# Will this change to a Trainium2 kernel pass its check?

The kernel runs 3 model parts in a row (fnetl, yuan, dsdec) on the 8 cores of one Trainium2 chip. It is written with Tile and Bass and kept as a source tree under src/, which a build step joins into one file. The check builds it, runs it in the instruction-level simulator with the race detector on, and compares the outputs with a reference. The source before the change passes.

## The change

~~~diff
--- a/src/dsdec/stage_cache.py
+++ b/src/dsdec/stage_cache.py
@@ -3,7 +3,8 @@
 from src.common.layout import cols
 from src.dsdec.config import KC, TILES
 ALU, BF = mybir.AluOpType, mybir.dt.bfloat16
-def turn_tiles(kit, banks, jobs):
+FED_AFTER = 4
+def turn_tiles(kit, banks, jobs, **fed):
     nc, a, pe = kit.nc, kit.arena, kit.pe
     left = []
     for n, (dst, tiles, rows) in enumerate(jobs):
@@ -17,6 +18,8 @@
         line, engine = (kit.dve, nc.vector) if n % 2 else (kit.act, nc.scalar)
         copy = nc.vector.tensor_copy if n % 2 else nc.scalar.copy
         pe.hold(engine, pe.tick(ins))
+        if fed and n == FED_AFTER:
+            kit.stream.feed(**fed, after=(pe, pe.n))
         left.append((line, line.tick(copy(dst, out))))
 def turn(kit, b, banks):
     a, pe, act, dve = kit.arena, kit.pe, kit.act, kit.dve
@@ -37,7 +40,7 @@
         m3, cos = a["M3"][:64, 0:64], a["TURN3"][:64, 0:1]
         dve.tick(nc.vector.scalar_tensor_tensor(m3, a["CB"][:64, IDENT : IDENT + 64], cos, a["M3"][:64, 64:128], ALU.mult, ALU.add))
         jobs = [(a["WUKT"][:, h, :], [a["WUK"][:, k, 128 * h : 128 * h + 128] for k in range(KC)], 128) for h in range(2)]
-        turn_tiles(kit, range(7), jobs + sequence_jobs(kit, b))
+        turn_tiles(kit, range(7), jobs + sequence_jobs(kit, b), until="WU3:1")
         s.last()
         s.ends(pe, *a.get("WUK", "CB", f"LAT{b}", f"ROT{b}"))
         s.ends(act, *a.get("WUKT", f"LATT{b}", f"ROTT{b}"))
--- a/src/fnetl/stage_ffn.py
+++ b/src/fnetl/stage_ffn.py
@@ -70,6 +70,8 @@
         s.ends(dve, *a.get("TABF", "CB"))
         nc.scalar.preload_act_table(GELU)
         kit.stream.feed(until="CSN", after=(pe, 2))
+        pe.hold(nc.gpsimd, 2)
+        pool.tick(nc.gpsimd.nop())
         dve.hold(nc.tensor, bias_done)
         filled = up(kit, ODD, (0, 1, 2, 3))
         down(kit, s, ODD, (4, 5, 6, 7, 0, 1, 2, 3), filled)
--- a/src/schedule.py
+++ b/src/schedule.py
@@ -42,8 +42,11 @@
     stage_rows.partial(kit)
     exchange.send(to_partner(lambda rank: a["PS"][:, 1 - rank % 2], a["PX"][:]))
     stage_rows.run(kit)
-    exchange.send(*halves(kit, "X1B"))
-    stage_ffn.odd(kit)
+    with exchange.over(*a.get("IN0", "IN1")):
+        odd, even = halves(kit, "X1B")
+        exchange.send(odd)
+        stage_ffn.odd(kit)
+        exchange.send(even)
     with exchange.over(*a.get("SUM0", "GZ", "RATEZ", "SUME")):
         exchange.send(scatter(a["OUT0"][:], a["SUM0"][:]))
         stage_ffn.even_up(kit)
@@ -55,15 +58,21 @@
 def yuan(kit):
     a, exchange, send = kit.arena, kit.exchange, kit.exchange.send
     with exchange.over(*a.get("SUM0", "SUM1", "IN0", "IN1", "RATE")):
+        sums, inputs = [list(parts) for parts in (scatter_parts(kit), halves(kit, "H2T"))]
         stage_attention.run(kit)
-        send(*scatter_parts(kit))
+        exchange.start(sums[0])
+        exchange.arrive(block=True)
+        exchange.start(sums[1])
+        exchange.arrive()
         stage_norm.even(kit)
-        yuan_norm.run(kit)
-        exchange.start(*halves(kit, "H2T"), gather(a["LNR"][:, 80:120], a["RATE"][:]))
+        yuan_norm.first(kit)
+        exchange.start(inputs[0])
         stage_norm.even_scaled(kit)
         stage_cache.turn(kit, 2, (4, 7, 5, 6))
         stage_norm.rows(kit, 3)
-        exchange.arrive(1, block=True)
+        yuan_norm.second(kit)
+        exchange.start(inputs[1], gather(a["LNR"][:, 80:120], a["RATE"][:]))
+        exchange.arrive(1)
         yuan_ffn.first(kit)
         exchange.arrive()
     send(rows_to_root(kit, 0, a["Y0R"][:80, :], lambda rows: rows))
--- a/src/yuan/stage_ffn.py
+++ b/src/yuan/stage_ffn.py
@@ -24,9 +24,10 @@
 def first(kit):
     pe = kit.pe
     with kit.section("yuan_ffn_first") as s:
-        kit.pool.hold(kit.nc.sync, kit.pool.tick(kit.nc.gpsimd.nop()))
         for m in range(4):
             ins = products(kit, m, 0, 1)
+            if m == 0:
+                pe.hold(kit.nc.sync, pe.tick(ins))
         pe.hold(kit.nc.gpsimd, pe.tick(ins))
         kit.pool.tick(kit.nc.gpsimd.nop())
         s.last()
@@ -61,7 +62,6 @@
         s.ends(act, a["GT"])
         s.ends(dve, *a.get("GT", "RATE"))
         s.ends(pe, *a.get("IN0", "IN1", "GATE0", "UP0", "GATE1", "UP1"))
-        kit.stream.feed(until="WU3:1", after=(pe, full))
         nc.scalar.preload_act_table_set(norm.TABLES)
         def product(blocks, outs):
             for m, out in zip(blocks, outs):
--- a/src/yuan/stage_norm.py
+++ b/src/yuan/stage_norm.py
@@ -3,29 +3,35 @@
 from src.common.constants import LAST, vec
 from src.yuan.config import D, KZ, LATE, ROWS
 ACTF, ALU = mybir.ActivationFunctionType, mybir.AluOpType
-def run(kit):
+TOTAL = 2
+def half(kit, s, part):
+    nc, a, pe, act, dve = kit.nc, kit.arena, kit.pe, kit.act, kit.dve
+    fold.start(kit, part, a["ZR"][:])
+    full, m = fold.receive(kit, s, f"SUM{part}", part), slice(KZ * part, KZ * part + KZ)
+    bank = a.bank(part, 320).rearrange("p (m t) -> p m t", m=KZ)
+    pe.hold(nc.vector, full)
+    scaled = dve.tick(nc.vector.tensor_tensor(a[f"H2T{part}"][:], bank, norm.along(vec(kit, "yuan_g_m", KZ * part, KZ), ROWS), ALU.mult))
+    s.ends(dve, a[f"H2T{part}"])
+    dve.hold(nc.scalar, scaled)
+    squared = act.tick(nc.scalar.activation(a["SQ2"][:, m, :], bank, ACTF.Square))
+    act.hold(nc.vector, squared)
+    dve.tick(nc.vector.tensor_copy(a["X2"][:, m, :], bank))
+    act.hold(nc.tensor, squared)
+    return norm.column_sum(kit, a.bank(TOTAL, ROWS), a["SQ2"][:, m, :], first=part == 0, last=part == 1)
+def first(kit):
+    a, pe, act, dve = kit.arena, kit.pe, kit.act, kit.dve
+    with kit.section("yuan_norm_first") as s:
+        pe.tick(half(kit, s, 0))
+        s.last()
+        s.ends(pe, *a.get("ZR", "SQ2", "ONES_B", "CB"))
+        s.ends(act, a["SQ2"])
+        s.ends(dve, *a.get("X2", "VECB"))
+        s.ends_all(pe, act, dve)
+def second(kit):
     nc, a, pe, act, dve = kit.nc, kit.arena, kit.pe, kit.act, kit.dve
     with kit.section("yuan_norm") as s:
-        z, total = a["ZR"][:], a.bank(2, ROWS)
-        for part in range(2):
-            fold.start(kit, part, z)
-        full, scaled = [fold.receive(kit, s, f"SUM{part}", part) for part in range(2)], []
-        banks = [a.bank(part, 320).rearrange("p (m t) -> p m t", m=KZ) for part in range(2)]
-        for part, bank in enumerate(banks):
-            pe.hold(nc.vector, full[part])
-            gain = norm.along(vec(kit, "yuan_g_m", KZ * part, KZ), ROWS)
-            scaled.append(dve.tick(nc.vector.tensor_tensor(a[f"H2T{part}"][:], bank, gain, ALU.mult)))
-            s.ends(dve, a[f"H2T{part}"])
-        for part, bank in enumerate(banks):
-            m = slice(KZ * part, KZ * part + KZ)
-            dve.hold(nc.scalar, scaled[part])
-            squared = act.tick(nc.scalar.activation(a["SQ2"][:, m, :], bank, ACTF.Square))
-            act.hold(nc.vector, squared)
-            dve.tick(nc.vector.tensor_copy(a["X2"][:, m, :], bank))
-            act.hold(nc.tensor, squared)
-            ins = norm.column_sum(kit, total, a["SQ2"][:, m, :], first=part == 0, last=part == 1)
-        pe.hold(nc.scalar, pe.tick(ins))
-        norm.inverse_rms(kit, total, ROWS, D)
+        pe.hold(nc.scalar, pe.tick(half(kit, s, 1)))
+        norm.inverse_rms(kit, a.bank(TOTAL, ROWS), ROWS, D)
         s.ends(act, a["LNR"])
         nc.scalar.preload_act_table(ACTF.Silu)
         dve.chain()
~~~

## Review

The diff adds pe.hold(nc.gpsimd, 2) and a gpsimd nop after the feed until CSN in src/fnetl/stage_ffn.py, and splits the X1B send around stage_ffn.odd in src/schedule.py. From that hunk: which engine, line and count does pe.hold(nc.gpsimd, 2) use, and what stands ahead of it in the section?

~~~text
$ cat -n src/fnetl/stage_ffn.py | sed -n '1,80p'
1	from concourse import mybir
2	from src.common import constants, evacuate, norm
3	from src.common.constants import vec
4	from src.common.layout import cols
5	from src.fnetl.config import EVEN, HALF, KD, KF, ODD, ROWS, part_of
6	from src.yuan.prepare import FoldHalves
7	GELU, ALU = mybir.ActivationFunctionType.Gelu_apprx_tanh, mybir.AluOpType
8	ALL = 8 * HALF
9	BIAS_BANK = 7
10	EVEN_BANKS, AHEAD = (5, 6, 7, 0, 1, 2, 3, 4), 6
11	def residual(kit):
12	    nc, a, dve, pool = kit.nc, kit.arena, kit.dve, kit.pool
13	    both = a["STAT"][:, 0:KD]
14	    dve.hold(nc.gpsimd, dve.tick(nc.vector.tensor_tensor(both, vec(kit, "fnetl_b_a0"), vec(kit, "fnetl_b_m0down"), ALU.add)))
15	    for part in (ODD, EVEN):
16	        x, rate = a["X1R"][:, part], part_of(a["LNR"][:, 80 : 80 + ROWS], part)
17	        pool.tick(nc.gpsimd.tensor_tensor(x, part_of(a["CV"][:], part), norm.over(rate, KD), ALU.mult))
18	        pool.chain()
19	        pool.tick(nc.gpsimd.tensor_tensor(x, x, norm.along(both, HALF), ALU.add))
20	def bias_of(kit):
21	    return kit.arena["STAT"][:, KD : KD + KF]
22	def hidden_bias(kit):
23	    nc, a, pe, dve = kit.nc, kit.arena, kit.pe, kit.dve
24	    column, sums = vec(kit, "fnetl_b_a0"), a.bank(BIAS_BANK, KF)
25	    for m in range(KF):
26	        for k in range(KD):
27	            ins = nc.tensor.matmul(sums[:, m : m + 1], a["WU1"][:, k, cols(m)], column[:, k : k + 1], start=k == 0, stop=k == KD - 1)
28	    pe.hold(nc.vector, pe.tick(ins))
29	    return dve.tick(nc.vector.tensor_tensor(bias_of(kit), sums, vec(kit, "fnetl_b_m0up"), ALU.add))
30	def up(kit, part, banks, meanwhile=None):
31	    nc, a, pe, act = kit.nc, kit.arena, kit.pe, kit.act
32	    got, out = a[f"IN{part}"][:].rearrange("p r (k t) -> p r k t", k=KD), a["H1"][:, :, ALL * part : ALL * part + ALL]
33	    filled = []
34	    for m in range(KF):
35	        for k in range(KD):
36	            ins = nc.tensor.matmul(a.bank(banks[m], ALL), a["WU1"][:, k, cols(m)], got[:, :, k, :], start=k == 0, stop=k == KD - 1)
37	            if m == k == 0:
38	                pe.tick(ins)
39	        full = pe.tick(ins)
40	        if meanwhile:
41	            meanwhile(m)
42	        pe.hold(nc.scalar, full)
43	        filled.append(act.tick(nc.scalar.activation(out[:, m, :], a.bank(banks[m], ALL), GELU, bias=bias_of(kit)[:, m : m + 1])))
44	    return filled
45	def down_products(kit, part, blocks, outs, filled=None):
46	    nc, a = kit.nc, kit.arena
47	    hidden = a["H1"][:, :, ALL * part : ALL * part + ALL]
48	    for i, ks in enumerate((range(KF // 2), range(KF // 2, KF))):
49	        done = []
50	        if filled and blocks[0] == 0:
51	            kit.stream.hold(nc.tensor, f"WD1:{i}")
52	        for m, out in zip(blocks, outs):
53	            for k in ks:
54	                if filled and m == 0:
55	                    kit.act.hold(nc.tensor, filled[k])
56	                ins = nc.tensor.matmul(out, a["WD1"][:, k, cols(m)], hidden[:, k, :], start=k == 0, stop=k == KF - 1)
57	            done.append(ins)
58	    return done
59	def down(kit, s, part, banks, filled=None, made=0, meanwhile=None):
60	    def product(blocks, outs):
61	        return down_products(kit, part, blocks, outs, filled)
62	    evacuate.by_receiver(kit, s, KD, banks, product, per_part=KD, tokens=HALF, part=part, made=made, after_pair=meanwhile)
63	def odd(kit):
64	    nc, a, pe, act, dve, pool = kit.nc, kit.arena, kit.pe, kit.act, kit.dve, kit.pool
65	    with kit.section("fnetl_ffn") as s:
66	        residual(kit)
67	        s.ends(pool, a["X1R"])
68	        bias_done = hidden_bias(kit)
69	        constants.cast_tables_rest(kit)
70	        s.ends(dve, *a.get("TABF", "CB"))
71	        nc.scalar.preload_act_table(GELU)
72	        kit.stream.feed(until="CSN", after=(pe, 2))
73	        dve.hold(nc.tensor, bias_done)
74	        filled = up(kit, ODD, (0, 1, 2, 3))
75	        down(kit, s, ODD, (4, 5, 6, 7, 0, 1, 2, 3), filled)
76	        s.ends_all(pe, act, dve)
77	        s.last()
78	        s.ends(pool, *a.get("CV", "STAT", "LNR"))
79	        s.ends(pe, *a.get("IN0", "H1", "WU1", "WD1", "VECB"))
80	        s.ends(act, *a.get("H1", "STAT"))
~~~

Lines 37-38 and 28 showed that the first pe tick is the bias matmul and the second the first IN0 matmul, issued after the new gpsimd hold at count 2; line 14 puts gpsimd behind dve. From that hold: where are hold, tick, chain, ends, feed, over, start and arrive defined in src?

~~~text
$ grep -rnE 'def (hold|tick|chain|ends|ends_all|last|section|feed|over|start|arrive|send|receive|halves|scatter_parts|first|second|by_receiver|fed|column_sum|partial|inverse_rms)\b|^class ' src
src/schedule.py:30:def halves(kit, name):
src/schedule.py:32:def scatter_parts(kit):
src/common/evacuate.py:2:def by_receiver(kit, s, blocks, banks, product, *, per_part, tokens, part=0, made=0, after_pair=None, after_part=None):
src/common/norm.py:4:def over(ap, blocks):
src/common/norm.py:8:def column_sum(kit, total, src, *, first=True, last=True):
src/common/norm.py:13:def inverse_rms(kit, total, tokens, width, rows=128, place=None):
src/common/section.py:1:class Section:
src/common/section.py:13:    def ends(self, line, *tensors):
src/common/section.py:15:    def ends_all(self, *lines):
src/common/section.py:20:    def last(self):
src/common/kit.py:6:class Kit:
src/common/kit.py:19:    def section(self, name):
src/common/arena.py:5:class Arena:
src/common/lines.py:1:class Line:
src/common/lines.py:6:    def tick(self, instruction):
src/common/lines.py:10:    def hold(self, engine, count=None):
src/common/lines.py:12:    def chain(self):
src/common/stream.py:7:class Stream:
src/common/stream.py:22:    def feed(self, size=None, *, until=None, after=None):
src/common/stream.py:37:    def start(self, load):
src/common/stream.py:54:    def hold(self, engine, *keys):
src/common/fold.py:4:def start(kit, bank, residual):
src/common/fold.py:7:def receive(kit, s, place, bank, *, first=False, cols=slice(0, 320), last=True):
src/common/exchange.py:7:class Part(NamedTuple):
src/common/exchange.py:28:class Exchange:
src/common/exchange.py:32:    def over(self, *outs, rooted=False):
src/common/exchange.py:39:    def send(self, *parts):
src/common/exchange.py:49:    def start(self, *parts):
src/common/exchange.py:55:    def arrive(self, count=None, *, block=False):
src/build.py:43:class Module:
src/fnetl/stage_rows.py:8:def partial(kit):
src/dsdec/loads.py:18:def first(kit):
src/dsdec/stage_queries.py:8:class Queries:
src/dsdec/stage_queries.py:51:def first(kit):
src/yuan/project.py:8:class Projection:
src/yuan/stage_ffn.py:24:def first(kit):
src/yuan/prepare.py:5:class FoldHalves:
src/yuan/attend.py:12:class Head:
~~~

The list placed feed and hold in src/common/stream.py, over, send, start and arrive in src/common/exchange.py lines 32-55, and tick and hold in src/common/lines.py. Following the reordered exchange calls in the diff: which engine issues each part, which semaphore does arrive wait on, and what does block do in src/common/exchange.py?

~~~text
$ cat -n src/common/exchange.py | sed -n '1,80p'
1	from contextlib import contextmanager
2	from typing import NamedTuple
3	from concourse import bass, mybir
4	from concourse.libnrt import PhysicalAddress, get_dma_mask_from_physical, logical_to_physical_core_id
5	CORES = [list(range(8))]
6	ARMS = 128
7	class Part(NamedTuple):
8	    src: object
9	    dst: object
10	    form: dict
11	    slot: object = None
12	    own: bool = True
13	    pair: bool = False
14	    def direct(self):
15	        return self.pair or self.slot is not None
16	def gather(src, dst):
17	    return Part(src, dst, dict(repeat="R p f -> S p R f"))
18	def scatter(src, dst):
19	    return Part(src, dst, dict(rearrange="R p S f -> S p R f"))
20	def scatter_tokens(src, dst):
21	    return Part(src, dst, dict(rearrange="R (S b) c -> S (b R) c"))
22	def scatter_rows(src, dst):
23	    return Part(src, dst, dict(rearrange="R (S h) c -> S R h c"))
24	def to_root(src, dst, slot, own=True):
25	    return Part(src, dst, {}, slot, own)
26	def to_partner(src, dst):
27	    return Part(src, dst, {}, pair=True)
28	class Exchange:
29	    def __init__(self, tc):
30	        self.tc, self.opened, self.sems, self.under_way = tc, None, [], []
31	    @contextmanager
32	    def over(self, *outs, rooted=False):
33	        outs = [out if isinstance(out, bass.AP) else out[:] for out in outs]
34	        with self.tc.collective(replica_groups=CORES, shared_outs=outs, sems=len(outs), alternate_barrier_sems=rooted) as cc:
35	            self.opened, self.sems = cc, list(cc.sems)
36	            yield
37	            assert not self.sems and not self.under_way, f"{len(self.sems)} sends are missing"
38	            self.opened = None
39	    def send(self, *parts):
40	        direct = [part for part in parts if part.direct()]
41	        if not self.opened:
42	            with self.over(*(part.dst for part in parts), rooted=len(direct) == len(parts)):
43	                return self.send(*parts)
44	        self.start(*(part for part in parts if not part.direct()))
45	        self.arrive(block=bool(direct))
46	        if direct:
47	            self._point_to_point([(part, self.sems.pop(0)) for part in direct])
48	        self.tc.no_sync_barrier()
49	    def start(self, *parts):
50	        for part in parts:
51	            arrived = self.sems.pop(0)
52	            step = self.opened.remote_dma_broadcast_einops(part.dst, part.src, remote_sem=arrived, **part.form)
53	            self.under_way.append((part.dst, arrived, step))
54	        self.tc.no_sync_barrier()
55	    def arrive(self, count=None, *, block=False):
56	        now, self.under_way = self.under_way[:count], self.under_way[count:] if count else []
57	        for dst, arrived, step in now:
58	            self.opened.wait_inc(arrived, step, acquire=[dst], block_collective=block)
59	    def _point_to_point(self, parts):
60	        cc = self.opened
61	        for arm in self.tc.SwitchCoreId([mybir.EngineType.Pool], n=ARMS):
62	            rank = rank_of(arm)
63	            for part, arrived in parts:
64	                to = core_of(arm, rank ^ 1 if part.pair else 0)
65	                if part.pair or rank or part.own:
66	                    src, dst = (part.src(rank), part.dst) if part.pair else (part.src, part.slot(rank))
67	                    engines = get_dma_mask_from_physical(int(arm), to.phys)
68	                    cc.remote_dma(dst, src, remote_sem=arrived, pid=to.pnc, routing_id=to.rid, dma_engine_mask=engines)
69	            for part, arrived in parts:
70	                senders = [rank ^ 1] if part.pair else [] if rank else range(0 if part.own else 1, 8)
71	                if senders:
72	                    masks = [get_dma_mask_from_physical(core_of(arm, r).phys, int(arm)) for r in senders]
73	                    cc.wait_inc(arrived, sum(mask.bit_count() for mask in masks), acquire=[part.dst])
74	    def on_root(self, engines):
75	        for arm in self.tc.SwitchCoreId(engines, n=ARMS):
76	            if rank_of(arm) == 0:
77	                yield arm
78	def rank_of(arm):
79	    return arm.logical % 8
80	def core_of(arm, rank):
~~~

Lines 49-58 showed that start pops one semaphore per part and queues a broadcast, and arrive waits with acquire on that destination; the issuing engine and the effect of block_collective were not shown. Following the diff's hunks in src/schedule.py: what are halves and scatter_parts, and in which order do stages run around the split sends?

~~~text
$ cat -n src/schedule.py | sed -n '1,80p'
1	from src.common.exchange import gather, scatter, scatter_rows, scatter_tokens, to_partner, to_root
2	from src.common.kit import Kit
3	from src.dsdec import config as dsdec_config
4	from src.dsdec import loads as dsdec_loads
5	from src.dsdec import stage_attend, stage_cache, stage_out, stage_queries
6	from src.dsdec import stage_ffn as dsdec_ffn
7	from src.dsdec import stage_finish as dsdec_finish
8	from src.fnetl import config as fnetl_config
9	from src.fnetl import loads as fnetl_loads
10	from src.fnetl import stage_ffn, stage_norm, stage_rows
11	from src.yuan import config as yuan_config
12	from src.yuan import loads as yuan_loads
13	from src.yuan import prepare, stage_attention, stage_finish
14	from src.yuan import stage_ffn as yuan_ffn
15	from src.yuan import stage_norm as yuan_norm
16	def spec():
17	    return {**fnetl_config.SPEC, **yuan_config.SPEC, **dsdec_config.SPEC}
18	def flat(t):
19	    return t[:].rearrange("p m t -> p (m t)")
20	def run(tc, ins, outs):
21	    kit = Kit(tc, ins, outs)
22	    kit.stream.plan(
23	        fnetl_loads.plan(kit), yuan_loads.plan(kit), yuan_loads.gate_up(kit, 0)[2:], dsdec_loads.sequence(kit, 2),
24	        yuan_loads.gate_up(kit, 1), yuan_loads.down(kit), dsdec_loads.first(kit), dsdec_loads.rest(kit),
25	    )
26	    fnetl(kit)
27	    yuan(kit)
28	    dsdec(kit)
29	    assert not kit.stream.pending, kit.stream.pending[0].key
30	def halves(kit, name):
31	    return (gather(flat(kit.arena[f"{name}{part}"]), kit.arena[f"IN{part}"][:]) for part in range(2))
32	def scatter_parts(kit):
33	    return (scatter(kit.arena[f"OUT{part}"][:], kit.arena[f"SUM{part}"][:]) for part in range(2))
34	def rows_to_root(kit, i, src, each):
35	    rows = kit.rows[i][:, :]
36	    return to_root(src, rows, lambda r: each(rows[r * rows.shape[0] // 8 : (r + 1) * rows.shape[0] // 8, :]))
37	def store(kit, engine, i):
38	    for _ in kit.exchange.on_root([engine.engine]):
39	        engine.dma_start(kit.outs[i][:, :], kit.rows[i][:, :])
40	def fnetl(kit):
41	    a, exchange = kit.arena, kit.exchange
42	    stage_rows.partial(kit)
43	    exchange.send(to_partner(lambda rank: a["PS"][:, 1 - rank % 2], a["PX"][:]))
44	    stage_rows.run(kit)
45	    exchange.send(*halves(kit, "X1B"))
46	    stage_ffn.odd(kit)
47	    with exchange.over(*a.get("SUM0", "GZ", "RATEZ", "SUME")):
48	        exchange.send(scatter(a["OUT0"][:], a["SUM0"][:]))
49	        stage_ffn.even_up(kit)
50	        prepare.turn_angles(kit, (2, 3))
51	        stage_norm.run(kit)
52	        exchange.send(gather(flat(a["ZR"]), a["GZ"][:]), gather(a["LNZ"][:, 40:80], a["RATEZ"][:]))
53	        stage_ffn.even_down(kit)
54	        exchange.send(scatter(a["OUT1"][:], a["SUME"][:]))
55	def yuan(kit):
56	    a, exchange, send = kit.arena, kit.exchange, kit.exchange.send
57	    with exchange.over(*a.get("SUM0", "SUM1", "IN0", "IN1", "RATE")):
58	        stage_attention.run(kit)
59	        send(*scatter_parts(kit))
60	        stage_norm.even(kit)
61	        yuan_norm.run(kit)
62	        exchange.start(*halves(kit, "H2T"), gather(a["LNR"][:, 80:120], a["RATE"][:]))
63	        stage_norm.even_scaled(kit)
64	        stage_cache.turn(kit, 2, (4, 7, 5, 6))
65	        stage_norm.rows(kit, 3)
66	        exchange.arrive(1, block=True)
67	        yuan_ffn.first(kit)
68	        exchange.arrive()
69	    send(rows_to_root(kit, 0, a["Y0R"][:80, :], lambda rows: rows))
70	    store(kit, kit.nc.gpsimd, 0)
71	    yuan_ffn.run(kit, dsdec_loads.keys(kit))
72	    last_rows = [gather(flat(a[f"P24{part}"]), a[f"GX{part}"][:]) for part in range(2)]
73	    rows = [scatter(a[f"OUT{part}"][:], a[f"IN{part}"][:]) for part in range(2)]
74	    send(*(x for pair in zip(last_rows, rows) for x in pair))
75	def dsdec(kit):
76	    nc, a, send = kit.nc, kit.arena, kit.exchange.send
77	    stage_cache.run(kit, 0)
78	    stage_queries.first(kit)
79	    stage_queries.run(kit)
80	    send(scatter_tokens(a["QS"][:], a["GQ"][:]))
~~~

The open points after src/common/exchange.py are the meaning of block_collective and of the no-sync barrier, which exchange.py lines 46-58 use on both the old and the new path. Following those names: which library files and lines define wait_inc, block_collective, no_sync_barrier and the collective context?

~~~text
$ grep -rnE 'block_collective|def no_sync_barrier|def wait_inc|def collective|def remote_dma_broadcast_einops' lib/concourse
(library or docs, not printed)
~~~

schedule.py lines 40-69 gave the order: the old code sends both X1B parts before odd, and yuan runs norms between sends. The library search pointed to lib/concourse/tile.py 607-806 and open_sends.py 656. Following those: what do a blocking wait and the collective's slot rules hold back, and what must a later send wait for?

~~~text
$ cat -n lib/concourse/tile.py | sed -n '727,806p'
(library or docs, not printed)
~~~

tile.py 727-806 showed that a blocking wait runs on Pool and holds this collective's later sends, while without block_collective the marker of a wait on one of the block's own slots executes nothing itself. Following kit.stream.feed in three hunks: which engine carries a load, which wait does after give it, and how does hold use it in src/common/stream.py?

~~~text
$ cat -n src/common/stream.py | sed -n '1,64p'
1	from collections import namedtuple
2	RING = 7
3	Load = namedtuple("Load", "key target dst src")
4	Ticket = namedtuple("Ticket", "section sem value")
5	def kilobytes(load):
6	    return load.dst.free_nbytes() / 1024
7	class Stream:
8	    def __init__(self, tc):
9	        self.nc = tc.nc
10	        self.sems = [tc.alloc_semaphore(f"stream_{i}") for i in range(RING)]
11	        self.counts = [0] * RING
12	        self.turn = 0
13	        self.section = None
14	        self.group = []
15	        self.pending, self.tickets = [], {}
16	        self.sides = [tc.alloc_semaphore(f"stream_side{i}") for i in range(2)]
17	    def enter(self, section):
18	        self.section, self.counts = section, [0] * RING
19	    def plan(self, *lists):
20	        for loads in lists:
21	            self.pending += loads
22	    def feed(self, size=None, *, until=None, after=None):
23	        if after:
24	            after[0].hold(self.nc.sync, after[1])
25	        if until:
26	            size = sum(map(kilobytes, self.pending[: 1 + max(i for i, x in enumerate(self.pending) if x.key == until)]))
27	        while self.pending and size >= kilobytes(self.pending[0]) - 0.01:
28	            load = self.pending.pop(0)
29	            size -= kilobytes(load)
30	            self.start(load)
31	    def aside(self, engine, loads, lane):
32	        for load in loads:
33	            engine.dma_start(load.dst, load.src).then_inc(self.sides[lane], 16)
34	        for load in loads:
35	            self.section.at(self.sides[lane], 16 * len(loads), (load.target,))
36	            self.tickets[load.key] = [Ticket(self.section, self.sides[lane], 16 * len(loads))]
37	    def start(self, load):
38	        engine = self.nc.sync
39	        if self.group and self.group[-1].key != load.key:
40	            self.close()
41	        i = self.turn % RING
42	        if not self.group and self.counts[i]:
43	            engine.wait_ge(self.sems[i], self.counts[i])
44	        engine.dma_start(load.dst, load.src).then_inc(self.sems[i], 16)
45	        self.counts[i] += 16
46	        self.group.append(load)
47	    def close(self):
48	        if self.group:
49	            i = self.turn % RING
50	            self.section.at(self.sems[i], self.counts[i], {id(load.target): load.target for load in self.group}.values())
51	            self.tickets.setdefault(self.group[0].key, []).append(Ticket(self.section, self.sems[i], self.counts[i]))
52	            self.group = []
53	            self.turn += 1
54	    def hold(self, engine, *keys):
55	        self.close()
56	        for ticket in (t for key in keys for t in self.tickets[key]):
57	            if ticket.section is self.section:
58	                engine.wait_ge(ticket.sem, ticket.value)
~~~

Following X1B, H2T, SUM0, IN0, CSN and WU3 from the diff and schedule.py: which lines place these tiles or write and end them?

~~~text
$ grep -rnE '"X1B|X1B\{|H2T|"CSN|WU3|WD1|SUM\{|"SUM[01]|"IN[01]|IN\{|"X2"|"SQ2"|"GATE1' src
src/schedule.py:31:    return (gather(flat(kit.arena[f"{name}{part}"]), kit.arena[f"IN{part}"][:]) for part in range(2))
src/schedule.py:33:    return (scatter(kit.arena[f"OUT{part}"][:], kit.arena[f"SUM{part}"][:]) for part in range(2))
src/schedule.py:45:    exchange.send(*halves(kit, "X1B"))
src/schedule.py:47:    with exchange.over(*a.get("SUM0", "GZ", "RATEZ", "SUME")):
src/schedule.py:48:        exchange.send(scatter(a["OUT0"][:], a["SUM0"][:]))
src/schedule.py:57:    with exchange.over(*a.get("SUM0", "SUM1", "IN0", "IN1", "RATE")):
src/schedule.py:62:        exchange.start(*halves(kit, "H2T"), gather(a["LNR"][:, 80:120], a["RATE"][:]))
src/schedule.py:73:    rows = [scatter(a[f"OUT{part}"][:], a[f"IN{part}"][:]) for part in range(2)]
src/common/plan.py:53:    "CSN": ("C", 11584, (80, 2, 4, 64), bf),
src/common/plan.py:57:    "WD1": ("D", 8192, (128, 4, 1024), bf),
src/common/plan.py:62:    "X1B0": ("W2", 3840, (128, 8, 40), bf),
src/common/plan.py:63:    "X1B1": ("W2", 4480, (128, 8, 40), bf),
src/common/plan.py:71:    "SUM0": ("H", 2048, (128, 8, 320), bf),
src/common/plan.py:72:    "SUM1": ("H", 7168, (128, 8, 320), bf),
src/common/plan.py:75:    "IN0": ("IN", 0, (128, 8, 320), bf),
src/common/plan.py:76:    "IN1": ("IN", 5120, (128, 8, 320), bf),
src/common/plan.py:79:    "GATE1": ("A", 22016, (128, 8, 688), bf),
src/common/plan.py:99:    "X2": ("W1", 0, (128, 16, 40), f32),
src/common/plan.py:102:    "SQ2": ("W2", 2560, (128, 16, 40), bf),
src/common/plan.py:103:    "H2T0": ("W2", 3840, (128, 8, 40), bf),
src/common/plan.py:104:    "H2T1": ("W2", 4480, (128, 8, 40), bf),
src/common/plan.py:113:    "WU3": ("A", 21888, (128, 16, 684), bf),
src/fnetl/stage_rows.py:33:            out = a[f"X1B{part}"]
src/fnetl/stage_ffn.py:32:    got, out = a[f"IN{part}"][:].rearrange("p r (k t) -> p r k t", k=KD), a["H1"][:, :, ALL * part : ALL * part + ALL]
src/fnetl/stage_ffn.py:51:            kit.stream.hold(nc.tensor, f"WD1:{i}")
src/fnetl/stage_ffn.py:56:                ins = nc.tensor.matmul(out, a["WD1"][:, k, cols(m)], hidden[:, k, :], start=k == 0, stop=k == KF - 1)
src/fnetl/stage_ffn.py:72:        kit.stream.feed(until="CSN", after=(pe, 2))
src/fnetl/stage_ffn.py:79:        s.ends(pe, *a.get("IN0", "H1", "WU1", "WD1", "VECB"))
src/fnetl/stage_ffn.py:91:        s.ends(pe, *a.get("IN1", "WU1"))
src/fnetl/stage_ffn.py:107:        s.ends(pe, *a.get("H1", "WD1"))
src/fnetl/loads.py:17:    return out + layout.load(kit, "WD1", "fnetl_w_m0down", 2)
src/fnetl/stage_norm.py:15:        full = summed(kit, s, ODD, "SUM0", (0, 1))
src/fnetl/stage_norm.py:22:        s.ends(pe, *a.get("CB", "IDF", "X1R", "VB", "SQ", "SQ2", "ONES_B", "H1", "WD1"))
src/fnetl/stage_norm.py:23:        s.ends(act, *a.get("VB", "VS", "CV", "SQ", "LNR", "Y0T", "EPS", "SQ2"))
src/dsdec/stage_ffn.py:26:            outs = (gates[m // 3][:count, m % 3, :], "WG3"), (ups[m // 3][at : at + count, m % 3, :], "WU3")
src/dsdec/stage_ffn.py:79:        s.ends(pe, *a.get("X3T", "GO0", "GO1", "CB", "SQ3", "ONES_B", "WG3", "WU3", "HID3", "WDN"))
src/dsdec/stage_attend.py:96:        kit.stream.feed(until="WU3:3", after=(kit.pool, kit.pool.tick(nc.gpsimd.nop())))
src/dsdec/loads.py:25:    out = layout.paired(layout.load(kit, "WG3", "dsdec_w_gate", 4), layout.load(kit, "WU3", "dsdec_w_up", 4))
src/yuan/stage_ffn.py:16:        got = a[f"IN{half}"][:].rearrange("p r (k t) -> p r k t", k=KD // 2)
src/yuan/stage_ffn.py:33:        s.ends(pe, *kit.arena.get("IN0", "GATE0", "UP0"))
(62 lines in all)
~~~

stream.py lines 22-44 put loads on nc.sync behind the after hold; plan.py lines 53-113 gave places, with H2T0/H2T1 and X1B0/X1B1 sharing W2 3840 and 4480. From tick, hold and ends on stage_ffn.py lines 66-78: what does a line increment and compare, and is the X1R end at line 67 a fixed count below the added nop's?

~~~text
$ grep -rnE '^class (Line|Section)|self\.n\b|\.sem\b|clear|then_inc|critical|self\.(ends|at|lines|line)\b|def (at|ends|ends_all|last|hold|tick|chain)|line\.' src/common
src/common/evacuate.py:10:                line.hold(nc.tensor, count)
src/common/evacuate.py:19:            left.append((line, line.tick(copy(to[:, :, m % per_part, :], out.rearrange("p (s t) -> p s t", s=8)))))
src/common/norm.py:29:        return line.tick(ins)
src/common/section.py:1:class Section:
src/common/section.py:4:        self.guard = kit.tc.tile_critical(name=name, done=self.done)
src/common/section.py:7:            line.n = 0
src/common/section.py:8:        self.kit.arena.touched.clear()
src/common/section.py:9:        self.kit.arena.used.clear()
src/common/section.py:13:    def ends(self, line, *tensors):
src/common/section.py:14:        self.at(line.sem, line.n, tensors)
src/common/section.py:15:    def ends_all(self, *lines):
src/common/section.py:17:            self.ends(line, *(self.kit.arena.banks[i] for i in sorted(self.kit.arena.touched)))
src/common/section.py:18:    def at(self, sem, value, tensors):
src/common/section.py:20:    def last(self):
src/common/section.py:22:            if line.n:
src/common/section.py:23:                line.chain()
src/common/section.py:24:                line.tick(line.engine.nop())
src/common/section.py:25:                self.at(line.sem, line.n, ())
src/common/section.py:32:            assert exc[0] or not line.n or (line.sem, line.n) in self.done, "last() is missing"
src/common/kit.py:14:        self.lines = (self.pe, self.act, self.dve, self.pool)
src/common/lines.py:1:class Line:
src/common/lines.py:4:        self.sem = tc.alloc_semaphore(f"line_{name}")
src/common/lines.py:5:        self.n = 0
src/common/lines.py:6:    def tick(self, instruction):
src/common/lines.py:7:        instruction.then_inc(self.sem, 1)
src/common/lines.py:8:        self.n += 1
src/common/lines.py:9:        return self.n
src/common/lines.py:10:    def hold(self, engine, count=None):
src/common/lines.py:11:        engine.wait_ge(self.sem, self.n if count is None else count)
src/common/lines.py:12:    def chain(self):
src/common/lines.py:13:        self.engine.wait_ge(self.sem, self.n)
src/common/stream.py:33:            engine.dma_start(load.dst, load.src).then_inc(self.sides[lane], 16)
src/common/stream.py:44:        engine.dma_start(load.dst, load.src).then_inc(self.sems[i], 16)
src/common/stream.py:54:    def hold(self, engine, *keys):
src/common/stream.py:58:                engine.wait_ge(ticket.sem, ticket.value)
~~~

The other half of the X1R question is whether the added nop on gpsimd can finish ahead of the tensor_tensor before it at stage_ffn.py line 19. Following gpsimd.nop from the diff: what do the pages in docs say of nop, the order of completions on one engine and the increments of unfinished instructions?

~~~text
$ grep -rnE '[Nn]op\b|nop\(|retire|complete[sd]? (in|out of) order|in-order|out of order|overtak|semaphore race|different increments|increments? (of|from|by) ' docs
(library or docs, not printed)
~~~

lines.py 6-13 and section.py 13-25 showed that ends takes the current count, so X1R ends at 4, and that last chains before its nop, unlike the added one. docs/trainium-docs/memories/02-psum.md 210-214 denies nop the meaning of completion; 02-tile.md 170-180 holds some of the section rules. Following those: how does Tile wait on such an end count?

~~~text
$ cat -n docs/trainium-docs/programming-models/02-tile.md | sed -n '158,184p'
(library or docs, not printed)
~~~

02-tile.md 158-184 leaves it to the kernel to list values at which the tiles are finished (line 168); it did not show whether entry waits merge. Following X1R from stage_ffn.py line 67, and W2 from plan.py: which lines use X1R after the section, and which tiles lie in W2 beside X1B1 or in the homes of OUT, H1 and CSN?

~~~text
$ grep -rnE 'X1R|"W2",|"H1": |"OUT[01]": |\("C", 1[0-9]{4}|\("D",|"LATT?2": |"WUKT?": ' src
src/common/plan.py:45:    "X1R": ("C", 0, (128, 2, 8, 40), f32),
src/common/plan.py:52:    "VECR": ("C", 10816, (128, 128), bf),
src/common/plan.py:53:    "CSN": ("C", 11584, (80, 2, 4, 64), bf),
src/common/plan.py:55:    "H1": ("C", 12800, (128, 4, 640), bf),
src/common/plan.py:56:    "WU1": ("D", 0, (128, 8, 512), bf),
src/common/plan.py:57:    "WD1": ("D", 8192, (128, 4, 1024), bf),
src/common/plan.py:60:    "CV": ("W2", 0, (128, 8, 80), f32),
src/common/plan.py:61:    "SQ": ("W2", 2560, (128, 8, 80), bf),
src/common/plan.py:62:    "X1B0": ("W2", 3840, (128, 8, 40), bf),
src/common/plan.py:63:    "X1B1": ("W2", 4480, (128, 8, 40), bf),
src/common/plan.py:66:    "SUME": ("C", 17920, (128, 8, 320), bf),
src/common/plan.py:70:    "VSE": ("C", 10240, (128, 8, 40), f32),
src/common/plan.py:73:    "OUT0": ("OUT", 0, (128, 8, 320), bf),
src/common/plan.py:74:    "OUT1": ("OUT", 5120, (128, 8, 320), bf),
src/common/plan.py:92:    "PTT": ("D", 0, (128, 2, 3, 320), bf),
src/common/plan.py:93:    "V": ("D", 3840, (128, 3, 256), bf),
src/common/plan.py:94:    "P": ("D", 5376, (128, 2, 3, 320), bf),
src/common/plan.py:95:    "QK": ("D", 9216, (128, 4, 320), bf),
src/common/plan.py:96:    "AB0": ("D", 11776, (128, 2, 2, 320), bf),
src/common/plan.py:98:    "MIX": ("D", 14336, (128, 2, 320), bf),
src/common/plan.py:100:    "GT": ("W2", 0, (128, 2, 2, 320), bf),
src/common/plan.py:102:    "SQ2": ("W2", 2560, (128, 16, 40), bf),
src/common/plan.py:103:    "H2T0": ("W2", 3840, (128, 8, 40), bf),
src/common/plan.py:104:    "H2T1": ("W2", 4480, (128, 8, 40), bf),
src/common/plan.py:116:    "LATT2": ("B", 16384, (128, 4, 1024), bf),
src/common/plan.py:120:    "WQ3": ("D", 0, (128, 16, 384), bf),
src/common/plan.py:124:    "LAT2": ("F", 16384, (128, 8, 512), bf),
src/common/plan.py:128:    "WUK": ("H", 0, (128, 4, 256), bf),
src/common/plan.py:130:    "WUKT": ("B", 30720, (128, 2, 512), bf),
src/common/plan.py:132:    "GX0": ("W2", 0, (128, 8, 192), bf),
src/common/plan.py:133:    "GX1": ("W2", 3072, (128, 8, 192), bf),
src/common/plan.py:141:    "DR": ("W2", 0, (128, 576), f32),
src/common/plan.py:142:    "SQ3": ("W2", 2560, (128, 16, 24), bf),
src/common/plan.py:143:    "H3T": ("W2", 3840, (128, 16, 24), bf),
src/common/plan.py:151:    "GT3": ("W2", 0, (128, 2, 6, 24), f32),
src/fnetl/stage_ffn.py:16:        x, rate = a["X1R"][:, part], part_of(a["LNR"][:, 80 : 80 + ROWS], part)
src/fnetl/stage_ffn.py:67:        s.ends(pool, a["X1R"])
src/fnetl/stage_norm.py:10:        fold.start(kit, bank, kit.arena["X1R"][:, part, 4 * h : 4 * h + 4, :].rearrange("p m t -> p (m t)"))
src/fnetl/stage_norm.py:22:        s.ends(pe, *a.get("CB", "IDF", "X1R", "VB", "SQ", "SQ2", "ONES_B", "H1", "WD1"))
src/fnetl/stage_norm.py:33:        s.ends(pe, *a.get("CB", "IDF", "X1R", "VBE", "SQE", "ONES_B"))
~~~

The last lines showed X1R in C from 0, folded at fnetl/stage_norm.py 10 and ended by PE at 22, after the odd section; W2 showed no other fnetl tile at X1B1's 4480, where H2T1 follows. Waits on X1R may be merged into later ones, which no line showed. Does the check report the X1R wait at 4 that the unchained nop can also meet?

## Verdict

1. The change splits the X1B send around odd, splits yuan_norm, moves the WU3 feed, and puts a Pool nop behind PE count 2 in odd.
2. Weightiest risk: residual ticks pool four times (stage_ffn.py 15-19: two parts, two ticks each). chain at 18 waits for tick 3 at most; no wait between tick 4 and the added nop covers that tick. Line 67 lists X1R at 4 (section.py 13-14).
3. Before, the next pool increment was last()'s nop, which chains first (section.py 22-24). Now a nop ticks 5 without a chain. 02-psum.md 210-214 says that, unless strict ordering is forced, a nop's increment can fire while earlier work of its engine still runs.
4. The nop waits for PE count 2, the first IN0 matmul. PE waits for dve's bias and the IN0 arrival; no line read makes it wait for pool tick 4. Ticks 1, 2, 3 and the nop can therefore meet a wait for 4, with X1R unfinished. fnetl/stage_norm.py 10 folds X1R later. It fires likely, unless Tile merges that wait with last()'s count; open.
5. X1B1 and H2T1 share W2 4480; X1B1 is now sent after odd. H1 and OUT0 lie in C and OUT (plan.py 55, 73), so odd's writes to them do not reach it.
6. Semaphore order matches the over lists (exchange.py 49-53, schedule.py 57). Blocking on SUM0 before SUM1 makes no cycle by tile.py 769-773, as every core sends SUM0 first. The banks between yuan halves and the bytes under the moved WU3 feed were not fully read: open, weighed less.

Forecast: semaphore race.

## The check

~~~text
tile_stack_fnetl_yuan_dsdec.py: 39 modules, 2087 lines
E   concourse.bass_interp.WorkerRaceCondition: Worker process crashed during simulation: 3 (exit code 1), 5 (exit code 1), 6 (exit code 1), 7 (exit code 1)
E   Worker 3 raised bass_rust.SemaphoreRace: PE (I-1021) waits for semaphore $104 line_pool >= 9, which can be met by Pool (I-721) (incremented it to 6), Pool (I-723) (incremented it to 7), Pool (I-724) (incremented it to 8), Pool (I-726) (incremented it to 9) and also by Pool (I-721) (incremented it to 6), Pool (I-723) (incremented it to 7), Pool (I-724) (incremented it to 8), Pool (I-726) (incremented it to 9), Pool (I-770) (incremented it to 10), Pool (I-875) (incremented it to 11): on hardware the wait may pass after either.
E   (The other workers' errors are in this exception's `raised`, and on stderr.)
1 failed
~~~

## Finding the cause

The check answered the open question: PE waits for line_pool at 9, and I-770 to 10 and I-875 to 11 can meet it too. Following those names from the output: which source lines does check.log tie to I-721, I-770, I-875 and I-1021, and does any other worker raise something else?

~~~text
$ grep -rnE 'I-(721|723|724|726|770|875|1021)\b|SemaphoreRace|RaceCondition|raised|stage_ffn|section\.py' check.log
29:bass_rust.SemaphoreRace: PE (I-1021) waits for semaphore $104 line_pool >= 9, which can be met by Pool (I-721) (incremented it to 6), Pool (I-723) (incremented it to 7), Pool (I-724) (incremented it to 8), Pool (I-726) (incremented it to 9) and also by Pool (I-721) (incremented it to 6), Pool (I-723) (incremented it
43:bass_rust.SemaphoreRace: PE (I-1021) waits for semaphore $104 line_pool >= 9, which can be met by Pool (I-721) (incremented it to 6), Pool (I-723) (incremented it to 7), Pool (I-724) (incremented it to 8), Pool (I-726) (incremented it to 9) and also by Pool (I-721) (incremented it to 6), Pool (I-723) (incremented it
57:bass_rust.SemaphoreRace: PE (I-1021) waits for semaphore $104 line_pool >= 9, which can be met by Pool (I-721) (incremented it to 6), Pool (I-723) (incremented it to 7), Pool (I-724) (incremented it to 8), Pool (I-726) (incremented it to 9) and also by Pool (I-721) (incremented it to 6), Pool (I-723) (incremented it
71:bass_rust.SemaphoreRace: PE (I-1021) waits for semaphore $104 line_pool >= 9, which can be met by Pool (I-721) (incremented it to 6), Pool (I-723) (incremented it to 7), Pool (I-724) (incremented it to 8), Pool (I-726) (incremented it to 9) and also by Pool (I-721) (incremented it to 6), Pool (I-723) (incremented it
85:E   concourse.bass_interp.WorkerRaceCondition: Worker process crashed during simulation: 3 (exit code 1), 5 (exit code 1), 6 (exit code 1), 7 (exit code 1)
86:E   Worker 3 raised bass_rust.SemaphoreRace: PE (I-1021) waits for semaphore $104 line_pool >= 9, which can be met by Pool (I-721) (incremented it to 6), Pool (I-723) (incremented it to 7), Pool (I-724) (incremented it to 8), Pool (I-726) (incremented it to 9) and also by Pool (I-721) (incremented it to 6), Pool (I-
87:E   (The other workers' errors are in this exception's `raised`, and on stderr.)
~~~

From the present text of the hunk in src/fnetl/stage_ffn.py, whose lines 63-79 tick the pool line in the diff: do the hold at 2 and the nop stand with no pool.chain between line 67 and the nop?

~~~text
$ cat -n src/fnetl/stage_ffn.py | sed -n '62,112p'
62	    evacuate.by_receiver(kit, s, KD, banks, product, per_part=KD, tokens=HALF, part=part, made=made, after_pair=meanwhile)
63	def odd(kit):
64	    nc, a, pe, act, dve, pool = kit.nc, kit.arena, kit.pe, kit.act, kit.dve, kit.pool
65	    with kit.section("fnetl_ffn") as s:
66	        residual(kit)
67	        s.ends(pool, a["X1R"])
68	        bias_done = hidden_bias(kit)
69	        constants.cast_tables_rest(kit)
70	        s.ends(dve, *a.get("TABF", "CB"))
71	        nc.scalar.preload_act_table(GELU)
72	        kit.stream.feed(until="CSN", after=(pe, 2))
73	        pe.hold(nc.gpsimd, 2)
74	        pool.tick(nc.gpsimd.nop())
75	        dve.hold(nc.tensor, bias_done)
76	        filled = up(kit, ODD, (0, 1, 2, 3))
77	        down(kit, s, ODD, (4, 5, 6, 7, 0, 1, 2, 3), filled)
78	        s.ends_all(pe, act, dve)
79	        s.last()
80	        s.ends(pool, *a.get("CV", "STAT", "LNR"))
81	        s.ends(pe, *a.get("IN0", "H1", "WU1", "WD1", "VECB"))
82	        s.ends(act, *a.get("H1", "STAT"))
83	        s.ends(dve, *a.get("STAT", "VECB"))
84	def even_up(kit):
85	    nc, a, pe, act, dve = kit.nc, kit.arena, kit.pe, kit.act, kit.dve
86	    with kit.section("fnetl_even_up") as s:
87	        folds = FoldHalves(kit, ("WK", range(KD)))
88	        up(kit, EVEN, (4, 5, 6, 7), lambda m: folds.steps(2))
89	        kit.stream.feed(until="WQ", after=(pe, 3))
90	        nc.scalar.preload_act_table_set(norm.TABLES)
91	        s.ends_all(pe, act)
92	        s.last()
93	        s.ends(pe, *a.get("IN1", "WU1"))
94	        s.ends(act, *a.get("H1", "STAT", "WK", "FOLD", "YGA"))
95	        s.ends(dve, *a.get("YGA", "WK", "FOLD"))
96	def even_down_ahead(kit, first, last):
97	    for m in range(first, last, 2):
98	        pair = (m, m + 1)
99	        kit.pe.tick(down_products(kit, EVEN, pair, [kit.arena.bank(EVEN_BANKS[n], ALL) for n in pair])[-1])
100	def even_down(kit):
101	    a, pe, act, dve = kit.arena, kit.pe, kit.act, kit.dve
102	    with kit.section("fnetl_even_down") as s:
103	        folds = FoldHalves(kit, ("WQ", range(KD)))
104	        folds.steps(2)
105	        down(kit, s, EVEN, EVEN_BANKS, made=AHEAD, meanwhile=lambda m: folds.steps(2))
106	        kit.stream.feed(until="LAT2", after=(pe, 1))
107	        s.ends_all(pe, act, dve)
108	        s.last()
109	        s.ends(pe, *a.get("H1", "WD1"))
110	        s.ends(act, *a.get("WQ", "FOLD", "YGA"))
111	        s.ends(dve, *a.get("YGA", "WQ", "FOLD"))
~~~

From section.last, which ticks the closing nop after a chain according to the section.py lines 20-25 printed before: does it cover every line with a count in lines 1-33 of src/common/section.py?

~~~text
$ cat -n src/common/section.py | sed -n '1,33p'
1	class Section:
2	    def __init__(self, kit, name):
3	        self.kit, self.done = kit, {}
4	        self.guard = kit.tc.tile_critical(name=name, done=self.done)
5	    def __enter__(self):
6	        for line in self.kit.lines:
7	            line.n = 0
8	        self.kit.arena.touched.clear()
9	        self.kit.arena.used.clear()
10	        self.kit.stream.enter(self)
11	        self.guard.__enter__()
12	        return self
13	    def ends(self, line, *tensors):
14	        self.at(line.sem, line.n, tensors)
15	    def ends_all(self, *lines):
16	        for line in lines:
17	            self.ends(line, *(self.kit.arena.banks[i] for i in sorted(self.kit.arena.touched)))
18	    def at(self, sem, value, tensors):
19	        self.done.setdefault((sem, value), []).extend(t[:] for t in tensors)
20	    def last(self):
21	        for line in self.kit.lines:
22	            if line.n:
23	                line.chain()
24	                line.tick(line.engine.nop())
25	                self.at(line.sem, line.n, ())
26	    def __exit__(self, *exc):
27	        self.kit.stream.close()
28	        listed = {t.name for tensors in self.done.values() for t in tensors}
29	        missing = {name for name in self.kit.arena.used if self.kit.arena.placed[name].name not in listed}
30	        assert exc[0] or not missing, f"done= leaves out {sorted(missing)}: the section would drain"
31	        for line in self.kit.lines:
32	            assert exc[0] or not line.n or (line.sem, line.n) in self.done, "last() is missing"
33	        return self.guard.__exit__(*exc)
~~~

The log named no source lines; four messages, all of them this SemaphoreRace on I-1021. stage_ffn.py 67-74 showed no chain between the X1R end and the nop, and section.py 20-25 showed that last chains each counted line before its own nop. Does a chain ahead of the added nop cure the race, and what does the check then report?

SemaphoreRace names PE (I-1021) waiting for line_pool at 9. The four increments to 6, 7, 8 and 9 match the four ticks of residual (stage_ffn.py 15-19), so the count at entry is 5 and 9 is the X1R end of line 67, listed by section.ends at count 4. I-770, to 10, is likely the nop of line 74, which the change added, and I-875, to 11, the nop of last. Line 18 chains only up to the tick before it, so no wait covers the fourth tick when the nop comes. A nop may signal while that tensor_tensor still runs, and the wait can then pass with X1R unfinished. Section.last avoids this by chaining first (section.py 23-24); line 74 did not.

~~~diff
--- a/src/fnetl/stage_ffn.py
+++ b/src/fnetl/stage_ffn.py
@@ -71,6 +71,7 @@
         nc.scalar.preload_act_table(GELU)
         kit.stream.feed(until="CSN", after=(pe, 2))
         pe.hold(nc.gpsimd, 2)
+        pool.chain()
         pool.tick(nc.gpsimd.nop())
         dve.hold(nc.tensor, bias_done)
         filled = up(kit, ODD, (0, 1, 2, 3))
~~~

The race on line_pool at 9 should go away, because the nop's increment then follows all four residual ticks. The kernel likely passes; if something else fails, it likely comes from the split yuan_norm or the moved WU3 feed, whose banks and bytes were not fully read.

~~~text
tile_stack_fnetl_yuan_dsdec.py: 39 modules, 2088 lines
Relative error of output 0 in the simulator: 3.311e-03
Relative error of output 1 in the simulator: 6.543e-03
Relative error of output 2 in the simulator: 7.509e-03
1 passed
~~~

## Why

In src/fnetl/stage_ffn.py, residual ticks line_pool four times, and its chain waits for no more than the third. Line 67 lists X1R at 4. The change added a Pool nop that ticks the same line with no chain between, so no printed wait made its increment follow the fourth. The check raised SemaphoreRace: PE waits for line_pool at 9, which increments to 6 through 9 can meet, and also a set including those to 10 and 11. With five counted at entry, 9 is likely X1R's end and 10 the added nop. Adding only pool.chain() before that nop made the check pass.

In the fnetl_ffn section, X1R's listed count held where a chain on line_pool stood between residual's last tick and the next nop that ticked the line, and failed where none did.

Read before the verdict: src/fnetl/stage_ffn.py:1-80, src/common/exchange.py:1-80, src/schedule.py:1-80, lib/concourse/tile.py:727-806, src/common/stream.py:1-64, docs/trainium-docs/programming-models/02-tile.md:158-184.
